# Will this change to a Trainium2 kernel pass its check?

The kernel runs 3 model parts in a row (ast, owsm, falcon3) on the 8 cores of one Trainium2 chip. It is written with Tile and Bass and kept as a source tree under src/, which a build step joins into one file. The check builds it, runs it in the instruction-level simulator with the race detector on, and compares the outputs with a reference. The source before the change passes.

## The change

~~~diff
--- a/src/ast/enter.py
+++ b/src/ast/enter.py
@@ -5,6 +5,8 @@
 BANK = 2
 def clear(k):
     k.pool.wait_ge(k.s.const, 3)
+    k.pool.memset(k.t.k[:], 0.0).then_inc(k.s.const, 1)
+    k.pool.wait_ge(k.s.const, 4)
     for layer in range(cfg.LAYERS):
         mem = k.pool.memset(getattr(k.t, f"a{layer}_o")[64:128, 1::2, :], 0.0)
     mem.then_inc(k.s.const, 1)
--- a/src/ast/layer.py
+++ b/src/ast/layer.py
@@ -6,30 +6,37 @@
 def wait_loads(k, engine, layer, first, count):
     for i in range(cfg.FIRST_LOAD + cfg.LOADS * layer + first, cfg.FIRST_LOAD + cfg.LOADS * layer + first + count):
         engine.wait_ge(k.s.ring[i % RING], 16 * (i // RING + 1))
-def fold_qkv(k, layer, pid):
+def _qkv(k, layer):
     t = k.t
+    at, g = cfg.bias_col(layer, 0), cfg.G_A + 6 * layer
+    return getattr(t, f"a{layer}_qkv"), t.vec0[:, g:g + 6], t.vec0[:, cfg.B_Q + layer:cfg.ROWS:2], t.bias[:, at:at + 3]
+def _up(k, layer):
+    t = k.t
+    at, g, own = cfg.bias_col(layer, 3), cfg.G_M + 6 * layer, cfg.B_UP + 3 * layer
+    return getattr(t, f"a{layer}_up"), t.vec0[:, g:g + 6], t.vec0[:, own:own + 3], t.bias[:, at:at + 3]
+def fold_products(k, layer, banks):
+    t = k.t
+    k.pe.wait_ge(k.s.pick, layer + 1)
+    b = cfg.B_A + 6 * layer
+    fold.products(k, _qkv(k, layer)[0], cfg.TILES, 3, t.vec0b[:, b:b + 6], banks[0])
+    wait_loads(k, k.pe, layer, cfg.UP, 1)
+    b = cfg.B_M + 6 * layer
+    fold.products(k, _up(k, layer)[0], cfg.TILES, 3, t.vec0b[:, b:b + 6], banks[1])
+def fold_finish(k, layer, banks):
+    for i, what in enumerate((_qkv, _up)):
+        w, gain, own, out = what(k, layer)
+        fold.finish(k, w, cfg.TILES, 3, gain, own, out, banks[i], 2 * layer + i)
+def pick(k, layer, pid):
     wait_loads(k, k.dve, layer, cfg.QKV, 3)
     enter.pick(k, layer, pid)
-    k.pe.wait_ge(k.s.pick, layer + 1)
-    at = cfg.bias_col(layer, 0)
-    a, b = cfg.G_A + 6 * layer, cfg.B_A + 6 * layer
-    fold.fold(k, getattr(t, f"a{layer}_qkv"), cfg.TILES, 3, t.vec0[:, a:a + 6], t.vec0b[:, b:b + 6],
-              t.vec0[:, cfg.B_Q + layer:cfg.ROWS:2], t.bias[:, at:at + 3], (3, 5)[layer], 2 * layer)
-def fold_up(k, layer):
-    t = k.t
-    wait_loads(k, k.pe, layer, cfg.UP, 1)
-    at = cfg.bias_col(layer, 3)
-    g, b, own = cfg.G_M + 6 * layer, cfg.B_M + 6 * layer, cfg.B_UP + 3 * layer
-    fold.fold(k, getattr(t, f"a{layer}_up"), cfg.TILES, 3, t.vec0[:, g:g + 6], t.vec0b[:, b:b + 6],
-              t.vec0[:, own:own + 3], t.bias[:, at:at + 3], (3, 5)[layer], 2 * layer + 1)
 def center(k, layer, c, half):
     at = 4 * layer + 2 * half + c + 1
-    norm.center(k, c, cfg.TILES, (4, 5)[c] if half == 0 else (6, 1)[c], 14 * layer + 7 * half, at, at, (0, 2)[half])
+    norm.center(k, c, cfg.TILES, (4, 5)[c] if half == 0 else (6, 1)[c], 14 * layer + 7 * half, at, at)
 def scale(k, layer, c, half):
     t = k.t
     e = cfg.EXCHANGES * layer + 4 * half + c
     norm.scale(k, c, cfg.TILES, (4, 5)[c] if half == 0 else (6, 1)[c], 14 * layer + 7 * half, t.eps[:, 0:1],
-               (t.an0, t.an1)[c], (t.ag0, t.ag1)[c], e, e - 4 if e >= 4 else None, (0, 2)[half])
+               (t.an0, t.an1)[c], (t.ag0, t.ag1)[c], e, e - 4 if e >= 4 else None)
 def carry(k, layer, half):
     at = (cfg.B_O, cfg.B_DOWN)[half] + 6 * layer
     for c in range(2):
@@ -43,33 +50,33 @@
     elif layer == 0:
         k.pe.wait_ge(s.fin, 3)
     project.project(k, c, getattr(t, f"a{layer}_qkv"), (t.ag0, t.ag1)[c], cfg.TILES, ((6, 7, 0), (1, 2, 3))[c], t.bias[:, at:at + 3],
-                    cfg.EXCHANGES * layer + c, 6 * layer, 4 * layer)
+                    cfg.EXCHANGES * layer + c, 6 * layer, 6 * layer)
 def attend(k, layer):
     t, s = k.t, k.s
     e = cfg.EXCHANGES * layer
     at = cfg.bias_col(layer, 2)
-    project.turn_v(k, 4, 4 * layer, layer)
+    project.turn_v(k, 4, 6 * layer, layer)
     mixes = (t.mixs0, t.mixs1)
     def send(c):
         mix = mixes[c][:].rearrange("p (s t) -> p s t", s=8)
         exchange.scatter(k, e + 2 + c, (t.mixg0, t.mixg1)[c][:], mix, "R p S t -> S p R t")
     for i in (2, 3, 6, 7):
         k.act.wait_ge(s.sent[i], 16 * layer)
-    attention.attention(k, t.bias[:, at:at + 1], 10 * layer, 2 * layer + 2, 4 * layer + 4, layer + 1,
+    attention.attention(k, t.bias[:, at:at + 1], 10 * layer, 2 * layer + 2, 6 * layer + 6, layer + 1,
                         lambda i: mixes[i // 3][:, i % 3 * 128:i % 3 * 128 + 128], {3: lambda: send(0), 5: lambda: send(1)},
-                        lambda step: None)
+                        lambda step: warm.warm(k, 7, 4 if step == 1 else 1))
 def mix_out(k, layer, c, tiles):
     t, s = k.t, k.s
     got, width = (t.mixg0, t.mixg1)[c], (48, 32)[c]
     mm = local.product(k, getattr(t, f"a{layer}_o"), got, 8, tiles, width, (7, 0)[c])
     if cfg.TILES - 1 in tiles:
         mm.then_inc(s.acc, 1)
-def between(k, layer):
+def between(k, layer, before, beside):
     s = k.s
     e = cfg.EXCHANGES * layer
     wait_loads(k, k.pe, layer, cfg.O_EVEN, 2)
-    warm.warm(k, 2, 8)
     k.pe.wait_ge(s.mix, 5 * layer + 5)
+    before()
     k.pe.wait_ge(s.arr[e + 2], 16)
     mix_out(k, layer, 0, range(0, 6))
     residual.add(k, 0, cfg.TILES, 7, 4 * layer + 1, 4 * layer + 1)
@@ -80,6 +87,8 @@
     mix_out(k, layer, 1, range(3, 6))
     residual.add(k, 1, cfg.TILES, 0, 4 * layer + 2, 4 * layer + 2)
     center(k, layer, 1, 1)
+    k.pe.wait_ge(s.res, 4 * layer + 3)
+    beside()
     scale(k, layer, 1, 1)
     carry(k, layer, 1)
     k.act.preload_act_table(AF.Gelu_apprx_tanh)
@@ -105,7 +114,7 @@
 def close_chunk(k, layer, c):
     mlp.sums(k, c, cfg.TILES, (2, 3)[c], cfg.EXCHANGES * layer + 6 + c)
     residual.add(k, c, cfg.TILES, (2, 3)[c], 4 * layer + 3 + c, 4 * layer + 3 + c)
-def layer(k, n, pid, late, ahead):
+def layer(k, n, late, before, beside, ahead):
     k.pe.wait_ge(k.s.da, 6 * n)
     k.pe.wait_ge(k.s.dd, 6 * n)
     for c in range(2):
@@ -115,13 +124,10 @@
         scale(k, n, c, 0)
     late()
     carry(k, n, 0)
-    if n == 0:
-        fold_qkv(k, 0, pid)
-        fold_up(k, 0)
     for c in range(2):
         project_chunk(k, n, c)
     attend(k, n)
-    between(k, n)
+    between(k, n, before, beside)
     ahead()
     for c in range(2):
         feed_chunk(k, n, c)
--- a/src/common/arena.py
+++ b/src/common/arena.py
@@ -31,7 +31,6 @@
     "ag0": (GATHER, [8, 6, 48], BF16),
     "ag1": (GATHER + 6144, [8, 6, 32], BF16),
     "q": (WORK, [640], BF16),
-    "k": (WORK + 1280, [640], BF16),
     "v": (WORK + 2560, [5, 128], BF16),
     "p": (WORK + 3840, [3, 640], BF16),
     "pt": (WORK + 7680, [3, 640], BF16),
@@ -44,6 +43,7 @@
     "hid": (WORK, [3, 640], BF16),
     "psrc0": (WORK + 3840, [8, 384], BF16),
     "psrc1": (WORK + 9984, [8, 256], BF16),
+    "k": (BRANCH + 20480, [2, 640], BF16),
     "vt": (INBOX, [640], BF16),
     "pdst0": (INBOX, [8, 384], BF16),
     "pdst1": (INBOX + 6144, [8, 256], BF16),
@@ -88,8 +88,8 @@
     "f_src": (BRANCH + 12512, [16, 96], BF16),
     "f_dst": (BRANCH + 15584, [2, 8, 96], BF16),
     "f_fin": (BRANCH + 18656, [2, 96], BF16),
-    "f_row": (BRANCH + 19040, [2, 128], BF16),
-    "f_all": (BRANCH + 19552, [8, 2, 128], BF16),
+    "f_row": (BRANCH + 23040, [2, 128], BF16),
+    "f_all": (BRANCH + 23552, [8, 2, 128], BF16),
     "f_gu0": (W_AST + 22528, [7, 2048], BF16),
     "f_gu1": (W_OWSM, [2, 2048], BF16),
     "f_gu2": (W_OWSM + 26624, [3, 2048], BF16),
--- a/src/common/attention.py
+++ b/src/common/attention.py
@@ -4,12 +4,11 @@
 HALF = 320
 def _scores(k, u, u0, posb):
     t, s = k.t, k.s
-    h = slice(u % 2 * 64, u % 2 * 64 + 64)
-    i = u // 2
+    h, i = u % 2, u // 2
     if u >= 2:
         k.pe.wait_ge(s.m if posb else s.p, u0 + u - 1)
     for half in range(2):
-        mm = k.pe.matmul(t.ps[:, u % 2 * 2 + half, 0:HALF], t.q[h, i * 128:(i + 1) * 128], t.k[h, half * HALF:(half + 1) * HALF],
+        mm = k.pe.matmul(t.ps[:, u % 2 * 2 + half, 0:HALF], t.q[:, i * 128:(i + 1) * 128], t.k[:, h, half * HALF:(half + 1) * HALF],
                          start=True, stop=True)
     mm.then_inc(s.s, 1)
 def _maximum(k, u, u0, posb):
--- a/src/common/fold.py
+++ b/src/common/fold.py
@@ -1,14 +1,13 @@
 from src.common.kit import OP
-def fold(k, w, tiles, parts, gain, bias, own, out, bank, i):
-    s, ps = k.s, k.t.ps
-    if i:
-        k.pe.wait_ge(s.fin, 2 * i - 1)
+def products(k, w, tiles, parts, bias, bank):
     for j in range(parts):
         for f in range(tiles):
-            mm = k.pe.matmul(ps[:, bank, j:j + 1], w[:, f, j * 128:(j + 1) * 128], bias[:, f:f + 1], start=f == 0, stop=f == tiles - 1)
-    mm.then_inc(s.fold, 1)
+            mm = k.pe.matmul(k.t.ps[:, bank, j:j + 1], w[:, f, j * 128:(j + 1) * 128], bias[:, f:f + 1], start=f == 0, stop=f == tiles - 1)
+    mm.then_inc(k.s.fold, 1)
+def finish(k, w, tiles, parts, gain, own, out, bank, i):
+    s = k.s
     k.dve.wait_ge(s.fold, i + 1)
-    k.dve.tensor_tensor(out, ps[:, bank, 0:parts], own, OP.add).then_inc(s.fin, 1)
+    k.dve.tensor_tensor(out, k.t.ps[:, bank, 0:parts], own, OP.add).then_inc(s.fin, 1)
     for f in range(tiles):
         mul = k.dve.tensor_scalar(w[:, f, :], w[:, f, :], gain[:, f:f + 1], None, OP.mult)
     mul.then_inc(s.fin, 1)
--- a/src/common/norm.py
+++ b/src/common/norm.py
@@ -1,7 +1,7 @@
-from src.common import exchange, warm
+from src.common import exchange
 from src.common.kit import AF, OP, WIDTH, bcast, own
 STEPS = 7
-def center(k, c, tiles, bank, n0, x0, r0, spare, src=None):
+def center(k, c, tiles, bank, n0, x0, r0, src=None):
     t, s = k.t, k.s
     w = WIDTH[c]
     total = t.ps[:, bank, 0:w]
@@ -10,7 +10,6 @@
     for f in range(tiles):
         mm = k.pe.matmul(total, t.ones[:], xb[:, f, :], start=f == 0, stop=f == tiles - 1)
     mm.then_inc(s.norm[c], 1)
-    warm.warm(k, spare, 3)
     k.dve.wait_ge(s.res, r0)
     k.dve.wait_ge(s.norm[c], n0 + 1)
     k.dve.scalar_tensor_tensor(d, bcast(total, 1, tiles), -1.0 / (tiles * 128), x, OP.mult, OP.add).then_inc(s.norm[c], 1)
@@ -20,7 +19,7 @@
     x, old = (own(a[:, 0:tiles, :], c) for a in (k.t.x, src or k.t.x))
     k.pool.wait_ge(k.s.norm[c], n0 + 2)
     k.pool.tensor_tensor(x, old, bcast(bias, 2, WIDTH[c]), OP.add).then_inc(k.s.bres, 1)
-def scale(k, c, tiles, bank, n0, eps, n, g, e, before, spare):
+def scale(k, c, tiles, bank, n0, eps, n, g, e, before):
     t, s = k.t, k.s
     w = WIDTH[c]
     total = t.ps[:, bank, 64:64 + w]
@@ -30,7 +29,6 @@
     for f in range(tiles):
         mm = k.pe.matmul(total, t.ones[:], sq[:, f, :], start=f == 0, stop=f == tiles - 1)
     mm.then_inc(s.norm[c], 1)
-    warm.warm(k, spare, 3)
     k.act.wait_ge(s.norm[c], n0 + 4)
     k.act.activation(log, total, AF.Ln, bias=eps, scale=1.0 / (tiles * 128)).then_inc(s.norm[c], 1)
     k.act.wait_ge(s.norm[c], n0 + 5)
--- a/src/common/project.py
+++ b/src/common/project.py
@@ -15,13 +15,15 @@
         q, got = t.q[:].rearrange("p (r t) -> p r t", t=OWN)[:, :, lo:lo + WIDTH[c]], blocks(got[:, ::-1], c)
     k.dve.tensor_scalar(q, got, bias[:, 0:1], 0.125, OP.add, OP.mult).then_inc(s.qin, 1)
     k.act.wait_ge(s.prj, j0 + 3 * c + 2)
-    k.act.activation(spread(t.k[:], c), blocks(t.ps[:, banks[1], 0:COLS[c]], c), AF.Identity, bias=bias[:, 1:2]).then_inc(s.kin, 1)
+    for h in range(2):
+        half = slice(64 * h, 64 * h + 64)
+        k.act.activation(spread(t.k[half, h, :], c), blocks(t.ps[half, banks[1], 0:COLS[c]], c), AF.Identity, bias=bias[half, 1:2]).then_inc(s.kin, 1)
     k.act.wait_ge(s.prj, j0 + 3 * c + 3)
     k.act.activation(spread(t.vt[:], c), blocks(t.ps[:, banks[2], 0:COLS[c]], c), AF.Copy).then_inc(s.kin, 1)
 def turn_v(k, bank, k0, v0):
     t, s = k.t, k.s
     ps = half_words(t, bank)[:, 0:640]
-    k.pe.wait_ge(s.kin, k0 + 4)
+    k.pe.wait_ge(s.kin, k0 + 6)
     for i in range(5):
         mm = k.pe.transpose(ps[:, i * 128:(i + 1) * 128], t.vt[:, i * 128:(i + 1) * 128], t.ident[:])
     mm.then_inc(s.vturn, 1)
--- a/src/owsm/config.py
+++ b/src/owsm/config.py
@@ -12,7 +12,7 @@
 ACC = BRES = 8
 NORM0 = 28
 FOLDS = 4
-PRJ, QIN, KIN, VIN = 12, 4, 8, 2
+PRJ, QIN, KIN, VIN = 12, 4, 12, 2
 UNITS = 20
 UP, DOWN = 12, 24
 
--- a/src/owsm/layer.py
+++ b/src/owsm/layer.py
@@ -16,8 +16,8 @@
 def first_norm(k, c):
     t = k.t
     k.dve.wait_ge(k.s.sent[5], 32)
-    norm.center(k, c, cfg.TILES, (4, 5)[c], cfg.NORM0, 9 + c, 8, 7, t.xb)
-    norm.scale(k, c, cfg.TILES, (4, 5)[c], cfg.NORM0, t.eps[:, 0:1], (t.on0, t.on1)[c], (t.og0, t.og1)[c], cfg.NORM + c, 12 + c, 7)
+    norm.center(k, c, cfg.TILES, (4, 5)[c], cfg.NORM0, 9 + c, 8, t.xb)
+    norm.scale(k, c, cfg.TILES, (4, 5)[c], cfg.NORM0, t.eps[:, 0:1], (t.on0, t.on1)[c], (t.og0, t.og1)[c], cfg.NORM + c, 12 + c)
 def projections(k):
     t, s = k.t, k.s
     for c in range(2):
@@ -49,7 +49,7 @@
             conv.merge_conv(k, 1, 1, 7, 1, ((s.wa, 1),))
     wait_loads(k, k.dve, cfg.POS, 2)
     bias = t.bias[:, cfg.QKV_BIAS + 2:cfg.QKV_BIAS + 3]
-    attention.attention(k, bias, cfg.UNITS, cfg.QIN + 2, cfg.KIN + 4, cfg.VIN + 1,
+    attention.attention(k, bias, cfg.UNITS, cfg.QIN + 2, cfg.KIN + 6, cfg.VIN + 1,
                         lambda i: t.mixs[:, 513 - 128 * i:641 - 128 * i], {5: lambda: att.send(k)}, lambda step: None, t.hank, beside)
 def merge_branches(k):
     t, s = k.t, k.s
@@ -67,8 +67,8 @@
 def second_norm(k, c):
     t = k.t
     merge.add(k, c, cfg.ACC + 1, cfg.BRES + 2)
-    norm.center(k, c, cfg.TILES, (6, 7)[c], cfg.NORM0 + 7, cfg.XB + 1 + c, cfg.RES + 1 + c, 4)
-    norm.scale(k, c, cfg.TILES, (6, 7)[c], cfg.NORM0 + 7, t.eps[:, 0:1], (t.on0, t.on1)[c], (t.og0, t.og1)[c], cfg.NORM_M + c, cfg.NORM + c, 4)
+    norm.center(k, c, cfg.TILES, (6, 7)[c], cfg.NORM0 + 7, cfg.XB + 1 + c, cfg.RES + 1 + c)
+    norm.scale(k, c, cfg.TILES, (6, 7)[c], cfg.NORM0 + 7, t.eps[:, 0:1], (t.on0, t.on1)[c], (t.og0, t.og1)[c], cfg.NORM_M + c, cfg.NORM + c)
 def feed_chunk(k, c):
     t, s = k.t, k.s
     if c == 0:
@@ -110,12 +110,13 @@
 def rest(k):
     t, s = k.t, k.s
     merge_branches(k)
+    setup.fold_products(k, 6, 3)
     for c in range(2):
         second_norm(k, c)
     for c in range(2):
         norm.carry(k, c, cfg.TILES, cfg.NORM0 + 7, t.vec1[:, cfg.B_MDOWN:cfg.B_MDOWN + 8])
     k.act.preload_act_table(AF.Silu)
-    setup.fold_weights(k, 6, 2)
+    setup.fold_finish(k, 6, 3)
     k.pe.wait_ge(s.fin, 13)
     warm.warm(k, 2, 8)
     feed_chunk(k, 0)
--- a/src/owsm/setup.py
+++ b/src/owsm/setup.py
@@ -19,16 +19,21 @@
     for i, at in enumerate((cfg.B_O, cfg.B_O, cfg.B_OUT, cfg.B_OUT)):
         op = k.dve.tensor_scalar(t.bmask[:, i, :], t.vec1[:, at:at + 8], t.edge[:, i % 2:i % 2 + 1], None, OP.mult)
     op.then_inc(k.s.dg, 1)
-def fold_weights(k, which, bank):
+def _parts(k, which):
     t = k.t
-    w, parts, gain, bias, own, out, first, count = {
+    return {
         4: (t.o_qkv, 3, cfg.G_A, cfg.B_A, cfg.B_Q, cfg.QKV_BIAS, cfg.QKV, 3),
         5: (t.o_in, 2, cfg.G_G, cfg.B_G, cfg.B_IN, cfg.IN_BIAS, cfg.IN, 1),
         6: (t.o_mup, 2, cfg.G_M, cfg.B_M, cfg.B_MUP, cfg.MUP_BIAS, cfg.MUP, 1),
     }[which]
+def fold_products(k, which, bank):
+    w, parts, _, bias, _, _, first, count = _parts(k, which)
     wait_loads(k, k.pe, first, count)
-    fold.fold(k, w, cfg.TILES, parts, t.vec1[:, gain:gain + 8], t.vec1b[:, bias:bias + 8], t.vec1[:, own:own + parts],
-              t.bias[:, out:out + parts], bank, which)
+    fold.products(k, w, cfg.TILES, parts, k.t.vec1b[:, bias:bias + 8], bank)
+def fold_finish(k, which, bank):
+    t = k.t
+    w, parts, gain, _, own, out, _, _ = _parts(k, which)
+    fold.finish(k, w, cfg.TILES, parts, t.vec1[:, gain:gain + 8], t.vec1[:, own:own + parts], t.bias[:, out:out + parts], bank, which)
 def diagonals(k):
     t = k.t
     for i in range(40):
--- a/src/schedule.py
+++ b/src/schedule.py
@@ -21,23 +21,27 @@
     k.y0 = nc.dram_tensor("y0_all", [640, 768], BF16)
     k.y1 = nc.dram_tensor("y1_all", [640, 1024], BF16)
     return k
-def prepare_second(k, pid):
-    ast_layer.fold_qkv(k, 1, pid)
-    ast_layer.fold_up(k, 1)
+def columns_of_owsm(k):
+    setup.columns(k, 4, ast_cfg.ROW_LOADS + owsm_cfg.ROW_LOADS, 3)
+def products_of_owsm(k):
+    setup.fold_products(k, 4, 7)
+    setup.fold_products(k, 5, 5)
 def prepare_owsm(k):
-    setup.columns(k, 5, ast_cfg.ROW_LOADS + owsm_cfg.ROW_LOADS, 3)
     setup.masks(k)
-    for i in (4, 5):
-        setup.fold_weights(k, i, 5)
+    setup.fold_finish(k, 4, 7)
+    setup.fold_finish(k, 5, 5)
     setup.diagonals(k)
 def end_section(k, i):
     for engine in (k.pe, k.act, k.dve, k.pool):
         engine.drain().then_inc(k.s.end[i], 1)
-def first_columns(k):
+def first_weights(k, pid):
+    ast_layer.pick(k, 0, pid)
     k.pe.wait_ge(k.s.rows, 16 * ast_cfg.ROW_LOADS)
     vectors.to_columns(k, k.t.rows0, ast_cfg.ROWS, 3, k.t.vec0, k.t.vec0b, 0)
     for engine in (k.pe, k.dve, k.pool):
         engine.wait_ge(k.s.vec, 3)
+    ast_layer.fold_products(k, 0, (3, 1))
+    ast_layer.fold_finish(k, 0, (3, 1))
 def start(k, pid, pid_dve):
     s = k.s
     stream.issue_rows(k, k.act, ast_plan.rows(k, pid))
@@ -46,9 +50,10 @@
     ast_enter.clear(k)
     ast_enter.enter(k)
     for engine in (k.pe, k.act, k.dve, k.pool):
-        engine.wait_ge(s.const, 4)
-    ast_layer.layer(k, 0, pid_dve, lambda: first_columns(k), lambda: prepare_second(k, pid_dve))
-    ast_layer.layer(k, 1, pid_dve, lambda: None, lambda: prepare_owsm(k))
+        engine.wait_ge(s.const, 5)
+    ast_layer.layer(k, 0, lambda: first_weights(k, pid_dve), lambda: ast_layer.pick(k, 1, pid_dve),
+                    lambda: ast_layer.fold_products(k, 1, (7, 5)), lambda: ast_layer.fold_finish(k, 1, (7, 5)))
+    ast_layer.layer(k, 1, lambda: None, lambda: columns_of_owsm(k), lambda: products_of_owsm(k), lambda: prepare_owsm(k))
     owsm_layer.begin(k)
 def gates(k):
     s = k.s
@@ -92,9 +97,9 @@
         every(*small, *heads, *own, *mlp, "vec*", "edge", "bmask", "rows*", "an*", "ag*", "mixs0", "mixs1", "mixg0", "mixg1", "xrow", "stage",
               "yrow", "a0_*", "a1_*", "on*", "og*", "mixs", "bsrc", "diag", "hank", "o_qkv", "o_in", "o_mup", "o_mdown", "o_out", "o_o"),
         every(*small, *heads, "edge", "bmask", "vec2", "yrow", "og*", "mixs", "mixg", "bsrc", "bdst", "cg", "gu", "gated", "pair", "gstat", "sb", "wpair",
-              "hank", "diag", "mdiag", "o_qkv", "o_in", "o_out", "o_merge", "f_gu0") + [k.y0[:, :]],
+              "hank", "diag", "mdiag", "o_qkv", "o_in", "o_out", "o_merge", "f_gu0", "f_gu1") + [k.y0[:, :]],
         every(*small, *own, *mlp, "vec1b", "edge", "bmask", "on*", "og*", "mixg", "pair", "wpair", "mdiag", "o_o", "o_merge", "o_mup", "o_mdown",
-              "f_gu1", "f_gu2", "f_gu3", "f_part", "f_got", "f_tile", "f_y"),
+              "f_gu2", "f_gu3", "f_part", "f_got", "f_tile", "f_y"),
         every("ident", "ones", "vec2", "eps", "ps", "x", "xb", "pdst*", "yrow", "f_y", "f_h", "f_sq", "f_log", "f_rms", "f_gate", "f_act", "f_up", "f_hid",
               "f_gu*", "f_down") + [k.y1[:, :]],
         every("ident", "ps", "f_hid", "f_down", "f_tile", "f_src", "f_dst", "f_fin", "f_row", "f_all"),
--- a/src/traffic.py
+++ b/src/traffic.py
@@ -21,15 +21,16 @@
     sp, s = k.sp, k.s
     loads = owsm_plan.loads(k)
     sp.wait_ge(s.arr[18], 16)
-    nxt = stream.issue(k, loads[10:11], nxt)
+    nxt = stream.issue(k, loads[10:12], nxt)
     sp.wait_ge(s.arr[20], 16)
-    nxt = stream.issue(k, loads[11:12] + f3_plan.gate_up(k, 0, 7), nxt)
+    sp.wait_ge(s.prj, 18)
+    nxt = stream.issue(k, f3_plan.gate_up(k, 0, 9), nxt)
     sp.wait_ge(s.arr[16], 16)
     return nxt
 def rest(k, nxt):
     sp, s = k.sp, k.s
     sp.wait_ge(s.arr[21], 16)
-    nxt = stream.issue(k, f3_plan.gate_up(k, 7, 12), nxt)
+    nxt = stream.issue(k, f3_plan.gate_up(k, 9, 12), nxt)
     sp.wait_ge(s.arr[24], 16)
     return stream.issue(k, f3_plan.gate_up(k, 12, 16), nxt)
 def gates(k, nxt):
~~~

## Review

The change moves tile k, splits the bias folds into products and finish, and drops the warm-up products of the norms. Where do k, BRANCH, WORK, INBOX and their byte neighbours lie in src/common/arena.py?

~~~text
$ cat -n src/common/arena.py | sed -n '1,80p'
1	from types import SimpleNamespace
2	from src.common.kit import BF16, F32
3	SMALL, OWN_AT, GATHER, WORK, INBOX, BRANCH, W_AST, W_OWSM, SIZE = 0, 4608, 13568, 23808, 38016, 48256, 76128, 128352, 212608
4	PLACES = {
5	    "ident": (0, [128], BF16),
6	    "ones": (256, [128], BF16),
7	    "vec0": (512, [84], F32),
8	    "vec0b": (864, [84], BF16),
9	    "vec1": (1056, [104], F32),
10	    "vec1b": (1472, [104], BF16),
11	    "vec2": (1696, [104], F32),
12	    "bias": (2112, [32], F32),
13	    "edge": (2240, [4], F32),
14	    "eps": (2272, [2], F32),
15	    "rows0": (2304, [128], BF16),
16	    "rows1": (2560, [128], BF16),
17	    "rows2": (2816, [128], BF16),
18	    "nmax": (3072, [4], F32),
19	    "rsum": (3104, [4], F32),
20	    "rinv": (3136, [4], F32),
21	    "lnv": (3168, [88], F32),
22	    "rstd": (3520, [88], F32),
23	    "mixq": (3872, [2, 128], BF16),
24	    "bmask": (4384, [4, 8], F32),
25	    "x": (OWN_AT, [8, 80], F32),
26	    "c": (OWN_AT + 2560, [8, 80], F32),
27	    "sq": (OWN_AT + 5120, [8, 80], BF16),
28	    "xb": (OWN_AT + 6400, [8, 80], BF16),
29	    "an0": (OWN_AT + 7680, [6, 48], BF16),
30	    "an1": (OWN_AT + 8256, [6, 32], BF16),
31	    "ag0": (GATHER, [8, 6, 48], BF16),
32	    "ag1": (GATHER + 6144, [8, 6, 32], BF16),
33	    "q": (WORK, [640], BF16),
34	    "k": (WORK + 1280, [640], BF16),
35	    "v": (WORK + 2560, [5, 128], BF16),
36	    "p": (WORK + 3840, [3, 640], BF16),
37	    "pt": (WORK + 7680, [3, 640], BF16),
38	    "mixs0": (WORK + 11520, [384], BF16),
39	    "mixs1": (WORK + 12288, [256], BF16),
40	    "mixg0": (WORK + 12864, [8, 48], BF16),
41	    "mixg1": (WORK + 13632, [8, 32], BF16),
42	    "mixs": (WORK + 11520, [642], BF16),
43	    "mixg": (WORK + 12864, [8, 82], BF16),
44	    "hid": (WORK, [3, 640], BF16),
45	    "psrc0": (WORK + 3840, [8, 384], BF16),
46	    "psrc1": (WORK + 9984, [8, 256], BF16),
47	    "vt": (INBOX, [640], BF16),
48	    "pdst0": (INBOX, [8, 384], BF16),
49	    "pdst1": (INBOX + 6144, [8, 256], BF16),
50	    "xrow": (BRANCH, [768], BF16),
51	    "stage": (BRANCH + 1536, [6, 3, 192], BF16),
52	    "yrow": (BRANCH + 10464, [1024], BF16),
53	    "on0": (OWN_AT + 7680, [8, 48], BF16),
54	    "on1": (OWN_AT + 8448, [8, 32], BF16),
55	    "og0": (GATHER, [8, 8, 48], BF16),
56	    "og1": (GATHER + 6144, [8, 8, 32], BF16),
57	    "cg": (INBOX + 1280, [8, 86], F32),
58	    "gu": (INBOX + 4032, [8, 86], BF16),
59	    "gated": (INBOX + 5408, [8, 82], BF16),
60	    "pair": (INBOX + 6720, [16, 82], BF16),
61	    "gstat": (INBOX + 9344, [2, 86], F32),
62	    "sb": (BRANCH, [2, 640], F32),
63	    "bsrc": (BRANCH + 5120, [2, 646], BF16),
64	    "bdst": (BRANCH + 7712, [8, 2, 86], BF16),
65	    "hank": (BRANCH + 12512, [2, 1152], BF16),
66	    "wpair": (BRANCH + 25312, [16, 80], BF16),
67	    "diag": (W_AST, [40, 128], BF16),
68	    "mdiag": (W_AST + 10240, [48, 128], BF16),
69	    "o_qkv": (W_OWSM, [8, 384], BF16),
70	    "o_in": (W_OWSM + 6144, [8, 256], BF16),
71	    "o_o": (W_OWSM + 10240, [8, 1024], BF16),
72	    "o_out": (W_OWSM + 26624, [8, 1024], BF16),
73	    "o_merge": (W_OWSM + 43008, [16, 1024], BF16),
74	    "o_mup": (W_OWSM + 75776, [8, 256], BF16),
75	    "o_mdown": (W_OWSM + 79872, [2, 1024], BF16),
76	    "f_part": (BRANCH, [8, 96], BF16),
77	    "f_got": (BRANCH + 1536, [8, 96], BF16),
78	    "f_tile": (BRANCH + 3072, [96], BF16),
79	    "f_y": (GATHER, [8, 96], BF16),
80	    "f_h": (GATHER + 1536, [16, 96], BF16),
~~~

The lines placed BRANCH at byte 48256 up to W_AST at 76128, hank at BRANCH+12512 and wpair at BRANCH+25312, while the new k takes BRANCH+20480 to +23040. Which further tiles lie in BRANCH, and how does the arena hand bytes out?

~~~text
$ cat -n src/common/arena.py | sed -n '80,119p'
80	    "f_h": (GATHER + 1536, [16, 96], BF16),
81	    "f_sq": (GATHER + 4608, [8, 96], BF16),
82	    "f_log": (GATHER + 6144, [96], F32),
83	    "f_rms": (GATHER + 6528, [96], F32),
84	    "f_gate": (BRANCH + 3264, [2, 192], F32),
85	    "f_act": (BRANCH + 4800, [2, 192], F32),
86	    "f_up": (BRANCH + 6336, [2, 192], F32),
87	    "f_hid": (BRANCH + 7872, [8, 96], BF16),
88	    "f_src": (BRANCH + 12512, [16, 96], BF16),
89	    "f_dst": (BRANCH + 15584, [2, 8, 96], BF16),
90	    "f_fin": (BRANCH + 18656, [2, 96], BF16),
91	    "f_row": (BRANCH + 19040, [2, 128], BF16),
92	    "f_all": (BRANCH + 19552, [8, 2, 128], BF16),
93	    "f_gu0": (W_AST + 22528, [7, 2048], BF16),
94	    "f_gu1": (W_OWSM, [2, 2048], BF16),
95	    "f_gu2": (W_OWSM + 26624, [3, 2048], BF16),
96	    "f_gu3": (W_OWSM + 10240, [4, 2048], BF16),
97	    "f_down": (W_OWSM + 43008, [8, 2048], BF16),
98	    "a0_qkv": (W_AST, [6, 384], BF16),
99	    "a0_o": (W_AST + 4608, [8, 768], BF16),
100	    "a0_up": (W_AST + 16896, [6, 384], BF16),
101	    "a0_down": (W_AST + 21504, [3, 768], BF16),
102	    "a1_qkv": (W_AST + 26112, [6, 384], BF16),
103	    "a1_o": (W_AST + 30720, [8, 768], BF16),
104	    "a1_up": (W_AST + 43008, [6, 384], BF16),
105	    "a1_down": (W_AST + 47616, [3, 768], BF16),
106	}
107	def place(nc):
108	    nc.alloc_sbuf_tensor("slab", [128, SIZE // 2], BF16)
109	    start = nc.sbuf_base - SIZE
110	    t = SimpleNamespace()
111	    for name, (offset, shape, dtype) in PLACES.items():
112	        setattr(t, name, nc.alloc_sbuf_tensor_at(name, [128, *shape], dtype, offset=start + offset))
113	    t.ps = nc.alloc_psum_tensor("banks", [128, 8, 512], F32)
114	    return t
115	def half_words(t, bank):
116	    return t.ps[:, bank, :].bitcast(BF16)
117	def touched(t, *names):
118	    hit = lambda name: any(name == x or x.endswith("*") and name.startswith(x[:-1]) for x in names)
119	    return [x[:] for name, x in vars(t).items() if hit(name)]
~~~

The arena placed tiles at fixed offsets, with f_fin ending at BRANCH+19040. f_gu1 lies at W_OWSM, the same bytes as o_qkv and the start of o_in, and the change loads it in the branches section. What do the unchanged traffic lines load at each point, and after which waits?

~~~text
$ cat -n src/traffic.py | sed -n '1,38p'
1	from src.ast import plan as ast_plan
2	from src.common import stream
3	from src.falcon3 import plan as f3_plan
4	from src.owsm import plan as owsm_plan
5	def ast(k, pid):
6	    sp, s = k.sp, k.s
7	    first, second, owsm = ast_plan.loads(k, 0), ast_plan.loads(k, 1), owsm_plan.loads(k)
8	    nxt = stream.issue(k, ast_plan.x_load(k) + first[0:4], 0)
9	    sp.wait_ge(s.arr[1], 16)
10	    nxt = stream.issue(k, first[4:7], nxt)
11	    sp.wait_ge(s.pick, 1)
12	    nxt = stream.issue(k, second[0:6], nxt)
13	    sp.wait_ge(s.arr[5], 16)
14	    nxt = stream.issue(k, second[6:7] + owsm[0:4], nxt)
15	    sp.wait_ge(s.arr[9], 16)
16	    stream.issue_rows(k, sp, owsm_plan.rows(k, pid))
17	    nxt = stream.issue(k, owsm[4:9], nxt)
18	    sp.wait_ge(s.arr[13], 16)
19	    return stream.issue(k, owsm[9:10], nxt)
20	def branches(k, nxt):
21	    sp, s = k.sp, k.s
22	    loads = owsm_plan.loads(k)
23	    sp.wait_ge(s.arr[18], 16)
24	    nxt = stream.issue(k, loads[10:11], nxt)
25	    sp.wait_ge(s.arr[20], 16)
26	    nxt = stream.issue(k, loads[11:12] + f3_plan.gate_up(k, 0, 7), nxt)
27	    sp.wait_ge(s.arr[16], 16)
28	    return nxt
29	def rest(k, nxt):
30	    sp, s = k.sp, k.s
31	    sp.wait_ge(s.arr[21], 16)
32	    nxt = stream.issue(k, f3_plan.gate_up(k, 7, 12), nxt)
33	    sp.wait_ge(s.arr[24], 16)
34	    return stream.issue(k, f3_plan.gate_up(k, 12, 16), nxt)
35	def gates(k, nxt):
36	    k.sp.wait_ge(k.s.arr[29], 16)
37	    stream.issue(k, f3_plan.down(k), nxt)
38	    k.sp.wait_ge(k.s.arr[27], 16)
~~~

Traffic gates most of the loads on arr counts, and o_qkv and o_in are read on the compute side. Which instructions of src/owsm/layer.py read o_qkv and o_in, and which prj counts follow them?

~~~text
$ cat -n src/owsm/layer.py | sed -n '1,80p'
1	from src.common import attention, mlp, norm, outlet, project, residual, warm
2	from src.common.kit import AF, EXP_SET, OP, own
3	from src.falcon3 import enter as f3
4	from src.owsm import att, branch, conv, merge, setup
5	from src.owsm import config as cfg
6	from src.owsm.setup import wait_loads
7	def enter(k, c, bank, sums_exchange):
8	    t, s = k.t, k.s
9	    mlp.sums(k, c, 6, bank, sums_exchange)
10	    k.dve.wait_ge(s.bres, 7 + c)
11	    k.dve.wait_ge(s.acc, 7 + c)
12	    w = (48, 32)[c]
13	    got = t.ps[:, bank, 0:6 * w].rearrange("p (f t) -> p f t", t=w)
14	    k.dve.tensor_tensor(own(t.xb[:, 0:6, :], c), got, own(t.x[:, 0:6, :], c), OP.add)
15	    k.dve.tensor_tensor(own(t.xb[:, 6:8, :], c), got[:, 0:2, :], own(t.x[:, 0:2, :], c), OP.add).then_inc(s.xb, 1)
16	def first_norm(k, c):
17	    t = k.t
18	    k.dve.wait_ge(k.s.sent[5], 32)
19	    norm.center(k, c, cfg.TILES, (4, 5)[c], cfg.NORM0, 9 + c, 8, 7, t.xb)
20	    norm.scale(k, c, cfg.TILES, (4, 5)[c], cfg.NORM0, t.eps[:, 0:1], (t.on0, t.on1)[c], (t.og0, t.og1)[c], cfg.NORM + c, 12 + c, 7)
21	def projections(k):
22	    t, s = k.t, k.s
23	    for c in range(2):
24	        branch.inputs(k, c)
25	    k.act.preload_act_table_set(EXP_SET)
26	    branch.send(k)
27	    for c in range(2):
28	        if c:
29	            k.pe.wait_ge(s.gelu, 2)
30	        project.project(k, c, t.o_qkv, (t.og0, t.og1)[c], cfg.TILES, ((0, 1, 2), (5, 6, 7))[c], t.bias[:, cfg.QKV_BIAS:cfg.QKV_BIAS + 3],
31	                        cfg.NORM + c, cfg.PRJ, cfg.KIN, True)
32	def attend(k):
33	    t, s = k.t, k.s
34	    project.turn_v(k, 7, cfg.KIN, cfg.VIN)
35	    k.pe.wait_ge(s.gelu, 4)
36	    def beside(step):
37	        if step == 1:
38	            branch.center(k)
39	        if step == 2:
40	            branch.scale(k)
41	        if step in (5, 6):
42	            conv.convolve(k, step - 5)
43	        if step in (8, 9):
44	            wait_loads(k, k.pe, cfg.OUT, 1)
45	            conv.output(k, step - 8)
46	        if step == 11:
47	            conv.merge_conv(k, 1, 0, 7, 0, ((s.loc, 2), (s.dg, 3)))
48	        if step == 12:
49	            conv.merge_conv(k, 1, 1, 7, 1, ((s.wa, 1),))
50	    wait_loads(k, k.dve, cfg.POS, 2)
51	    bias = t.bias[:, cfg.QKV_BIAS + 2:cfg.QKV_BIAS + 3]
52	    attention.attention(k, bias, cfg.UNITS, cfg.QIN + 2, cfg.KIN + 4, cfg.VIN + 1,
53	                        lambda i: t.mixs[:, 513 - 128 * i:641 - 128 * i], {5: lambda: att.send(k)}, lambda step: None, t.hank, beside)
54	def merge_branches(k):
55	    t, s = k.t, k.s
56	    wait_loads(k, k.pe, cfg.MERGE, 2)
57	    k.pe.wait_ge(s.mix, cfg.UNITS // 2 + 5)
58	    k.pe.wait_ge(s.wa, 2)
59	    merge.product(k, 1)
60	    wait_loads(k, k.pe, cfg.O, 1)
61	    for r in range(2):
62	        att.output(k, r)
63	    for r in range(2):
64	        conv.merge_conv(k, 0, r, (4, 5)[r], 2 + r, ((s.att, r + 1),))
65	    k.pe.wait_ge(s.wa, 4)
66	    merge.product(k, 0)
67	def second_norm(k, c):
68	    t = k.t
69	    merge.add(k, c, cfg.ACC + 1, cfg.BRES + 2)
70	    norm.center(k, c, cfg.TILES, (6, 7)[c], cfg.NORM0 + 7, cfg.XB + 1 + c, cfg.RES + 1 + c, 4)
71	    norm.scale(k, c, cfg.TILES, (6, 7)[c], cfg.NORM0 + 7, t.eps[:, 0:1], (t.on0, t.on1)[c], (t.og0, t.og1)[c], cfg.NORM_M + c, cfg.NORM + c, 4)
72	def feed_chunk(k, c):
73	    t, s = k.t, k.s
74	    if c == 0:
75	        k.pe.wait_ge(s.fin, 14)
76	        wait_loads(k, k.pe, cfg.MDOWN, 1)
77	    mlp.up(k, c, t.o_mup, (t.og0, t.og1)[c], cfg.TILES, cfg.HIDDEN, AF.Silu, t.bias[:, cfg.MUP_BIAS:cfg.MUP_BIAS + 2], cfg.NORM_M + c, cfg.UP + 2 * c)
78	    if c == 0:
79	        k.pe.wait_ge(s.norm[1], cfg.NORM0 + 14)
80	        for engine in (k.act, k.dve):
~~~

The layer showed both branch.inputs calls before the project calls with o_qkv, from count cfg.PRJ, but o_in is not named there. Which lines over src/ name o_qkv, o_in, f_gu or wait on prj, so that f_gu1's new write has all its rivals listed?

~~~text
$ grep -rnE 'o_qkv|o_in\b|f_gu|s\.prj|wpair|f_row|f_all|gate_up' src
src/traffic.py:26:    nxt = stream.issue(k, loads[11:12] + f3_plan.gate_up(k, 0, 7), nxt)
src/traffic.py:32:    nxt = stream.issue(k, f3_plan.gate_up(k, 7, 12), nxt)
src/traffic.py:34:    return stream.issue(k, f3_plan.gate_up(k, 12, 16), nxt)
src/schedule.py:93:              "yrow", "a0_*", "a1_*", "on*", "og*", "mixs", "bsrc", "diag", "hank", "o_qkv", "o_in", "o_mup", "o_mdown", "o_out", "o_o"),
src/schedule.py:94:        every(*small, *heads, "edge", "bmask", "vec2", "yrow", "og*", "mixs", "mixg", "bsrc", "bdst", "cg", "gu", "gated", "pair", "gstat", "sb", "wpair",
src/schedule.py:95:              "hank", "diag", "mdiag", "o_qkv", "o_in", "o_out", "o_merge", "f_gu0") + [k.y0[:, :]],
src/schedule.py:96:        every(*small, *own, *mlp, "vec1b", "edge", "bmask", "on*", "og*", "mixg", "pair", "wpair", "mdiag", "o_o", "o_merge", "o_mup", "o_mdown",
src/schedule.py:97:              "f_gu1", "f_gu2", "f_gu3", "f_part", "f_got", "f_tile", "f_y"),
src/schedule.py:99:              "f_gu*", "f_down") + [k.y1[:, :]],
src/schedule.py:100:        every("ident", "ps", "f_hid", "f_down", "f_tile", "f_src", "f_dst", "f_fin", "f_row", "f_all"),
src/schedule.py:132:        store(k, out, t.f_all[0:96, :, half, :])
src/common/arena.py:66:    "wpair": (BRANCH + 25312, [16, 80], BF16),
src/common/arena.py:69:    "o_qkv": (W_OWSM, [8, 384], BF16),
src/common/arena.py:70:    "o_in": (W_OWSM + 6144, [8, 256], BF16),
src/common/arena.py:91:    "f_row": (BRANCH + 19040, [2, 128], BF16),
src/common/arena.py:92:    "f_all": (BRANCH + 19552, [8, 2, 128], BF16),
src/common/arena.py:93:    "f_gu0": (W_AST + 22528, [7, 2048], BF16),
src/common/arena.py:94:    "f_gu1": (W_OWSM, [2, 2048], BF16),
src/common/arena.py:95:    "f_gu2": (W_OWSM + 26624, [3, 2048], BF16),
src/common/arena.py:96:    "f_gu3": (W_OWSM + 10240, [4, 2048], BF16),
src/common/project.py:10:        mm.then_inc(s.prj, 1)
src/common/project.py:11:    k.dve.wait_ge(s.prj, j0 + 3 * c + 1)
src/common/project.py:17:    k.act.wait_ge(s.prj, j0 + 3 * c + 2)
src/common/project.py:19:    k.act.wait_ge(s.prj, j0 + 3 * c + 3)
src/owsm/layer.py:30:        project.project(k, c, t.o_qkv, (t.og0, t.og1)[c], cfg.TILES, ((0, 1, 2), (5, 6, 7))[c], t.bias[:, cfg.QKV_BIAS:cfg.QKV_BIAS + 3],
src/owsm/setup.py:25:        4: (t.o_qkv, 3, cfg.G_A, cfg.B_A, cfg.B_Q, cfg.QKV_BIAS, cfg.QKV, 3),
src/owsm/setup.py:26:        5: (t.o_in, 2, cfg.G_G, cfg.B_G, cfg.B_IN, cfg.IN_BIAS, cfg.IN, 1),
src/owsm/merge.py:9:                mm = k.pe.matmul(t.ps[:, bank, f * 80:f * 80 + 80], t.o_merge[:, i, at:at + 128], t.wpair[:, i, :],
src/owsm/plan.py:30:    out = [(t.o_qkv[:, :, i * 128:(i + 1) * 128], tiles("w_" + name)) for i, name in enumerate("qkv")]
src/owsm/plan.py:31:    out.append((t.o_in[:], tiles("w_in")))
src/owsm/conv.py:47:    k.act.copy(t.wpair[:, lo:lo + 4, :], _tiles(t, bank, 80)).then_inc(s.wa, 1)
src/owsm/branch.py:12:            mm = k.pe.matmul(t.ps[:, banks[j], 0:COLS[c]], t.o_in[:, f, j * 128:(j + 1) * 128], g[:, :, f, :],
src/falcon3/down.py:43:    k.dve.tensor_copy(out=t.f_row[0:N, half, :], in_=ps).then_inc(s.fo, 1)
src/falcon3/down.py:45:    exchange.gather(k, cfg.OUT + half, t.f_all[0:N, :, half, :], t.f_row[0:N, half, :], "R p c -> S p R c")
src/falcon3/config.py:3:GROUPS = (("f_gu0", 0, 7), ("f_gu1", 7, 9), ("f_gu2", 9, 12), ("f_gu3", 12, 16))
src/falcon3/plan.py:9:def gate_up(k, lo, hi):
~~~

The list shows o_qkv handed to project, o_in read at src/owsm/branch.py line 12, both tiles named for the folds at src/owsm/setup.py lines 25 and 26, and prj waits at three lines of project.py. Which banks and fin waits do projections, between and feeding have in src/ast/layer.py?

~~~text
$ cat -n src/ast/layer.py | sed -n '27,106p'
27	    norm.center(k, c, cfg.TILES, (4, 5)[c] if half == 0 else (6, 1)[c], 14 * layer + 7 * half, at, at, (0, 2)[half])
28	def scale(k, layer, c, half):
29	    t = k.t
30	    e = cfg.EXCHANGES * layer + 4 * half + c
31	    norm.scale(k, c, cfg.TILES, (4, 5)[c] if half == 0 else (6, 1)[c], 14 * layer + 7 * half, t.eps[:, 0:1],
32	               (t.an0, t.an1)[c], (t.ag0, t.ag1)[c], e, e - 4 if e >= 4 else None, (0, 2)[half])
33	def carry(k, layer, half):
34	    at = (cfg.B_O, cfg.B_DOWN)[half] + 6 * layer
35	    for c in range(2):
36	        norm.carry(k, c, cfg.TILES, 14 * layer + 7 * half, k.t.vec0[:, at:at + 6])
37	def project_chunk(k, layer, c):
38	    t, s = k.t, k.s
39	    at = cfg.bias_col(layer, 0)
40	    if c == 0:
41	        k.pe.wait_ge(s.fin, 4 * layer + 2)
42	        warm.warm(k, 6, 6)
43	    elif layer == 0:
44	        k.pe.wait_ge(s.fin, 3)
45	    project.project(k, c, getattr(t, f"a{layer}_qkv"), (t.ag0, t.ag1)[c], cfg.TILES, ((6, 7, 0), (1, 2, 3))[c], t.bias[:, at:at + 3],
46	                    cfg.EXCHANGES * layer + c, 6 * layer, 4 * layer)
47	def attend(k, layer):
48	    t, s = k.t, k.s
49	    e = cfg.EXCHANGES * layer
50	    at = cfg.bias_col(layer, 2)
51	    project.turn_v(k, 4, 4 * layer, layer)
52	    mixes = (t.mixs0, t.mixs1)
53	    def send(c):
54	        mix = mixes[c][:].rearrange("p (s t) -> p s t", s=8)
55	        exchange.scatter(k, e + 2 + c, (t.mixg0, t.mixg1)[c][:], mix, "R p S t -> S p R t")
56	    for i in (2, 3, 6, 7):
57	        k.act.wait_ge(s.sent[i], 16 * layer)
58	    attention.attention(k, t.bias[:, at:at + 1], 10 * layer, 2 * layer + 2, 4 * layer + 4, layer + 1,
59	                        lambda i: mixes[i // 3][:, i % 3 * 128:i % 3 * 128 + 128], {3: lambda: send(0), 5: lambda: send(1)},
60	                        lambda step: None)
61	def mix_out(k, layer, c, tiles):
62	    t, s = k.t, k.s
63	    got, width = (t.mixg0, t.mixg1)[c], (48, 32)[c]
64	    mm = local.product(k, getattr(t, f"a{layer}_o"), got, 8, tiles, width, (7, 0)[c])
65	    if cfg.TILES - 1 in tiles:
66	        mm.then_inc(s.acc, 1)
67	def between(k, layer):
68	    s = k.s
69	    e = cfg.EXCHANGES * layer
70	    wait_loads(k, k.pe, layer, cfg.O_EVEN, 2)
71	    warm.warm(k, 2, 8)
72	    k.pe.wait_ge(s.mix, 5 * layer + 5)
73	    k.pe.wait_ge(s.arr[e + 2], 16)
74	    mix_out(k, layer, 0, range(0, 6))
75	    residual.add(k, 0, cfg.TILES, 7, 4 * layer + 1, 4 * layer + 1)
76	    center(k, layer, 0, 1)
77	    k.pe.wait_ge(s.arr[e + 3], 16)
78	    mix_out(k, layer, 1, range(0, 3))
79	    scale(k, layer, 0, 1)
80	    mix_out(k, layer, 1, range(3, 6))
81	    residual.add(k, 1, cfg.TILES, 0, 4 * layer + 2, 4 * layer + 2)
82	    center(k, layer, 1, 1)
83	    scale(k, layer, 1, 1)
84	    carry(k, layer, 1)
85	    k.act.preload_act_table(AF.Gelu_apprx_tanh)
86	def feed_chunk(k, layer, c):
87	    t, s = k.t, k.s
88	    at = cfg.bias_col(layer, 3)
89	    if c == 0:
90	        k.pe.wait_ge(s.fin, 4 * layer + 4)
91	        warm.warm(k, 2, 6)
92	    mlp.up(k, c, getattr(t, f"a{layer}_up"), (t.ag0, t.ag1)[c], cfg.TILES, cfg.HIDDEN, AF.Gelu_apprx_tanh, t.bias[:, at:at + 3],
93	           cfg.EXCHANGES * layer + 4 + c, 6 * layer + 3 * c)
94	    if c == 0:
95	        wait_loads(k, k.pe, layer, cfg.DOWN, 1)
96	        k.pe.wait_ge(s.norm[1], 14 * layer + 14)
97	        k.pe.wait_ge(s.fin, (7, 11)[layer])
98	        for engine in (k.act, k.dve):
99	            engine.wait_ge(s.sent[2], 16 * layer + 16)
100	            engine.wait_ge(s.sent[3], 16 * layer + 16)
101	    else:
102	        k.act.preload_act_table_set(EXP_SET)
103	    mlp.down(k, c, getattr(t, f"a{layer}_down"), cfg.TILES, cfg.HIDDEN, 6 * layer + 3 * c + 3, 12 * layer)
104	    mlp.send(k, c, cfg.TILES, 12 * layer, cfg.EXCHANGES * layer + 6 + c)
105	def close_chunk(k, layer, c):
106	    mlp.sums(k, c, cfg.TILES, (2, 3)[c], cfg.EXCHANGES * layer + 6 + c)
~~~

layer.py waits fin 7 or 11 only before mlp.down. Does mlp.up write bank 7 or 5 before the new fold_finish has read them?

~~~text
$ cat -n src/common/mlp.py | sed -n '1,50p'
1	from src.common import exchange
2	from src.common.kit import AF, COLS, FIRST, WIDTH, blocks
3	UP = (2, 3, 4)
4	RING = (5, 6, 7, 0, 1)
5	def up(k, c, w, g, tiles, hidden, func, bias, e, u0):
6	    t, s = k.t, k.s
7	    k.pe.wait_ge(s.arr[e], 16)
8	    for h in range(hidden):
9	        for f in range(tiles):
10	            mm = k.pe.matmul(t.ps[:, UP[h], 0:COLS[c]], w[:, f, h * 128:(h + 1) * 128], g[:, :, f, :], start=f == 0, stop=f == tiles - 1)
11	        mm.then_inc(s.up, 1)
12	    for h in range(hidden):
13	        k.act.wait_ge(s.up, u0 + h + 1)
14	        k.act.activation(t.hid[:, h, FIRST[c]:FIRST[c] + COLS[c]], t.ps[:, UP[h], 0:COLS[c]], func, bias=bias[:, h:h + 1]).then_inc(s.act, 1)
15	def down(k, c, w, tiles, hidden, a0, d0):
16	    t, s = k.t, k.s
17	    width = tiles * WIDTH[c]
18	    src = (t.psrc0, t.psrc1)[c][:, :, 0:width]
19	    k.pe.wait_ge(s.act, a0)
20	    for f in range(tiles):
21	        d = c * tiles + f
22	        bank = RING[d % 5]
23	        if d >= 5:
24	            k.pe.wait_ge(s.dd if (d - 5) % 2 else s.da, d0 // 2 + (d - 5) // 2 + 1)
25	        for h in range(hidden):
26	            mm = k.pe.matmul(t.ps[:, bank, 0:COLS[c]], w[:, h, f * 128:(f + 1) * 128], t.hid[:, h, FIRST[c]:FIRST[c] + COLS[c]],
27	                             start=h == 0, stop=h == hidden - 1)
28	        mm.then_inc(s.down, 1)
29	        out = src[:, :, f * WIDTH[c]:(f + 1) * WIDTH[c]]
30	        got = blocks(t.ps[:, bank, 0:COLS[c]], c)
31	        if d % 2:
32	            k.dve.wait_ge(s.down, d0 + d + 1)
33	            k.dve.tensor_copy(out=out, in_=got).then_inc(s.dd, 1)
34	        else:
35	            k.act.wait_ge(s.down, d0 + d + 1)
36	            k.act.activation(out, got, AF.Copy).then_inc(s.da, 1)
37	def send(k, c, tiles, d0, e):
38	    t, s = k.t, k.s
39	    width = tiles * WIDTH[c]
40	    d = (c + 1) * tiles
41	    k.pool.wait_ge(s.da, d0 // 2 + (d + 1) // 2)
42	    k.pool.wait_ge(s.dd, d0 // 2 + d // 2)
43	    exchange.scatter(k, e, (t.pdst0, t.pdst1)[c][:, :, 0:width], (t.psrc0, t.psrc1)[c][:, :, 0:width], "R p S c -> S p R c")
44	def sums(k, c, tiles, bank, e):
45	    t, s = k.t, k.s
46	    width = tiles * WIDTH[c]
47	    k.pe.wait_ge(s.arr[e], 16)
48	    for r in range(8):
49	        mm = k.pe.matmul(t.ps[:, bank, 0:width], t.ident[:], (t.pdst0, t.pdst1)[c][:, r, 0:width], start=r == 0, stop=r == 7)
50	    mm.then_inc(s.acc, 1)
~~~

mlp.up writes banks 2, 3, 4 and down starts at bank 5 after the fin 7 or 11 wait. In which order does src/ast/plan.py list the layer loads, and does the UP load of layer 1 lie in second[0:6] or behind the arr 5 wait in src/traffic.py line 13?

~~~text
$ cat -n src/ast/plan.py | sed -n '1,32p'
1	from concourse import bass
2	from src.ast import config as cfg
3	def shards():
4	    eight, four = ("core_a", "core_b", "hbm"), ("core_a", "core_b")
5	    out = {"ast_x": (eight, None), "ast_w_up": (None, None, eight), "ast_b_up": (None, eight), "ast_w_down": (None, eight, None)}
6	    for name in ("q", "k", "v"):
7	        out["ast_w_" + name] = (None, None, four)
8	        out["ast_b_" + name] = (None, four)
9	    return out
10	def rows(k, pid):
11	    ins, r = k.ins, k.t.rows0
12	    out = []
13	    for name, at in (("g_a", cfg.G_A), ("b_a", cfg.B_A), ("b_o", cfg.B_O), ("g_m", cfg.G_M), ("b_m", cfg.B_M), ("b_down", cfg.B_DOWN)):
14	        out.append((r[at:at + 12, :], ins["ast_" + name][:, :].rearrange("l (f p) -> (l f) p", p=128)))
15	    out.append((r[cfg.B_UP:cfg.B_UP + 6, :], ins["ast_b_up"][:, :].rearrange("l (f p) -> (l f) p", p=128)))
16	    for i, name in enumerate(("b_q", "b_k", "b_v")):
17	        for h, col in enumerate(((pid % 2) * 128, 64)):
18	            at = cfg.B_Q + 2 * i
19	            out.append((r[at:at + 2, h * 64:h * 64 + 64], ins["ast_" + name][:, bass.ds(col, 64)]))
20	    return out
21	def x_load(k):
22	    return [(k.t.xrow[0:80, :], k.ins["ast_x"][:, :])]
23	def loads(k, layer):
24	    ins, t = k.ins, k.t
25	    o, up, down = (getattr(t, f"a{layer}_{name}") for name in ("o", "up", "down"))
26	    rows_o = ins["ast_w_o"][layer].rearrange("(j r) c -> r j c", r=192)
27	    out = [(t.stage[:, :, i, :], ins["ast_w_" + name][layer].rearrange("(f p) c -> p f c", p=128)) for i, name in enumerate("qkv")]
28	    out.append((up[:], ins["ast_w_up"][layer].rearrange("(f p) c -> p f c", p=128)))
29	    out.append((o[:, 0::2, :], rows_o[0:128]))
30	    out.append((o[0:64, 1::2, :], rows_o[128:192]))
31	    out.append((down[:], ins["ast_w_down"][layer].rearrange("(f p) c -> p f c", p=128)))
32	    return out
~~~

UP is index 3, inside second[0:6] after pick 1. Which engines does enter.py use for clear, enter and pick, and which tiles do they read and write?

~~~text
$ cat -n src/ast/enter.py | sed -n '1,27p'
1	from concourse import bass
2	from src.ast import config as cfg
3	from src.common.arena import half_words
4	from src.common.kit import OWN, own
5	BANK = 2
6	def clear(k):
7	    k.pool.wait_ge(k.s.const, 3)
8	    for layer in range(cfg.LAYERS):
9	        mem = k.pool.memset(getattr(k.t, f"a{layer}_o")[64:128, 1::2, :], 0.0)
10	    mem.then_inc(k.s.const, 1)
11	def enter(k):
12	    t, s = k.t, k.s
13	    ps = half_words(t, BANK)[:, 0:cfg.TILES * OWN].rearrange("p (f t) -> p f t", t=OWN)
14	    k.pe.wait_ge(s.const, 2)
15	    k.pe.wait_ge(s.ring[0], 16)
16	    for f in range(cfg.TILES):
17	        mm = k.pe.transpose(ps[:, f, :], t.xrow[0:OWN, f * 128:(f + 1) * 128], t.ident[0:OWN, 0:OWN])
18	    mm.then_inc(s.turn, 1)
19	    k.dve.wait_ge(s.turn, 1)
20	    for c in range(2):
21	        k.dve.tensor_copy(out=own(t.xb[:, 0:cfg.TILES, :], c), in_=own(ps, c)).then_inc(s.xb, 1)
22	        k.dve.tensor_copy(out=own(t.x[:, 0:cfg.TILES, :], c), in_=own(ps, c)).then_inc(s.res, 1)
23	def pick(k, layer, pid):
24	    t, s = k.t, k.s
25	    w = getattr(t, f"a{layer}_qkv")[:].rearrange("p f (i c) -> p f i c", i=3)
26	    k.dve.tensor_copy(out=w[:, :, :, 0:64], in_=t.stage[:, :, :, bass.ds((pid % 2) * 128, 64)])
27	    k.dve.tensor_copy(out=w[:, :, :, 64:128], in_=t.stage[:, :, :, 64:128]).then_inc(s.pick, 1)
~~~

enter raises res twice, so 4*layer+3 is the add of chunk 0 that reads bank 7; const counts stand at 3 before clear. Where does the rest of src/owsm/layer.py order the fin 12 wait, the projections and merge_branches?

~~~text
$ cat -n src/owsm/layer.py | sed -n '72,133p'
72	def feed_chunk(k, c):
73	    t, s = k.t, k.s
74	    if c == 0:
75	        k.pe.wait_ge(s.fin, 14)
76	        wait_loads(k, k.pe, cfg.MDOWN, 1)
77	    mlp.up(k, c, t.o_mup, (t.og0, t.og1)[c], cfg.TILES, cfg.HIDDEN, AF.Silu, t.bias[:, cfg.MUP_BIAS:cfg.MUP_BIAS + 2], cfg.NORM_M + c, cfg.UP + 2 * c)
78	    if c == 0:
79	        k.pe.wait_ge(s.norm[1], cfg.NORM0 + 14)
80	        for engine in (k.act, k.dve):
81	            engine.wait_ge(s.sent[cfg.MIX % 8], 16 * (cfg.MIX // 8 + 1))
82	    mlp.down(k, c, t.o_mdown, cfg.TILES, cfg.HIDDEN, cfg.UP + 2 * c + 2, cfg.DOWN)
83	    k.dve.wait_ge(s.da, cfg.DOWN // 2 + 4 * c + 4)
84	    k.dve.wait_ge(s.dd, cfg.DOWN // 2 + 4 * c + 4)
85	    k.dve.wait_ge(s.bres, cfg.BRES + 4)
86	def close_chunk(k, c):
87	    mlp.sums(k, c, cfg.TILES, (2, 3)[c], cfg.SUMS + c)
88	    residual.add(k, c, cfg.TILES, (2, 3)[c], cfg.ACC + 2 + c, cfg.BRES + 4)
89	def begin(k):
90	    k.pe.wait_ge(k.s.da, 12)
91	    k.pe.wait_ge(k.s.dd, 12)
92	    for c in range(2):
93	        enter(k, c, (2, 3)[c], 14 + c)
94	        first_norm(k, c)
95	    for c in range(2):
96	        norm.carry(k, c, cfg.TILES, cfg.NORM0, k.t.vec1[:, cfg.B_MERGE:cfg.B_MERGE + 8], k.t.xb)
97	    outlet.rows(k, 6, 6, cfg.XB, 1, 0)
98	    k.act.preload_act_table(AF.Gelu_apprx_tanh)
99	    setup.pads(k)
100	def branches(k):
101	    s = k.s
102	    k.pe.wait_ge(s.fin, 12)
103	    k.pe.wait_ge(s.row, 1)
104	    warm.warm(k, 6, 8)
105	    setup.merge_diagonals(k)
106	    projections(k)
107	    k.pool.wait_ge(s.arr[cfg.BRANCH + 1], 16)
108	    outlet.send(k, 6, k.y0, 16, 0)
109	    attend(k)
110	def rest(k):
111	    t, s = k.t, k.s
112	    merge_branches(k)
113	    for c in range(2):
114	        second_norm(k, c)
115	    for c in range(2):
116	        norm.carry(k, c, cfg.TILES, cfg.NORM0 + 7, t.vec1[:, cfg.B_MDOWN:cfg.B_MDOWN + 8])
117	    k.act.preload_act_table(AF.Silu)
118	    setup.fold_weights(k, 6, 2)
119	    k.pe.wait_ge(s.fin, 13)
120	    warm.warm(k, 2, 8)
121	    feed_chunk(k, 0)
122	    mlp.send(k, 0, cfg.TILES, cfg.DOWN, cfg.SUMS)
123	    f3.part(k, 1)
124	    feed_chunk(k, 1)
125	    f3.part(k, 0)
126	    f3.part(k, 2)
127	    f3.send(k)
128	    mlp.send(k, 1, cfg.TILES, cfg.DOWN, cfg.SUMS + 1)
129	    k.act.preload_act_table_set(EXP_SET)
130	    f3.gather(k)
131	def output(k):
132	    outlet.rows(k, cfg.TILES, 7, cfg.XB + 4, 2, 1)
133	    outlet.send(k, cfg.TILES, k.y1, 27, 1)
~~~

branches waits fin 12 before projections. Which bank does att.output use, and does it or its reader hold bank 3 when the o_mup fold writes it?

~~~text
$ cat -n src/owsm/att.py | sed -n '1,18p'
1	from src.common import exchange, local
2	from src.common.kit import OP, bcast, windows
3	from src.owsm import config as cfg
4	WIDE = 82
5	BANKS = (2, 3)
6	def send(k):
7	    exchange.scatter(k, cfg.MIX, k.t.mixg[:], windows(k.t.mixs[:], 80, WIDE), "R p S t -> S p R t")
8	def output(k, r):
9	    t, s = k.t, k.s
10	    k.pe.wait_ge(s.arr[cfg.MIX], 16)
11	    local.product(k, t.o_o, t.mixg, 8, range(4 * r, 4 * r + 4), WIDE, BANKS[r], 4 * r).then_inc(s.at, 1)
12	    ps = t.ps[:, BANKS[r], 0:4 * WIDE].rearrange("p (f t) -> p f t", t=WIDE)
13	    out, own = t.pair[:, 4 * r:4 * r + 4, :], t.vec1[:, cfg.B_O + 4 * r:cfg.B_O + 4 * r + 4]
14	    k.dve.wait_ge(s.at, r + 1)
15	    k.dve.tensor_tensor(out[:, :, 1:81], ps[:, :, 1:81], bcast(own, 2, 80), OP.add)
16	    for i, col in enumerate((0, 81)):
17	        op = k.dve.scalar_tensor_tensor(out[:, :, col], ps[:, :, col], t.edge[:, i:i + 1], t.bmask[:, i, 4 * r:4 * r + 4], OP.mult, OP.add)
18	    op.then_inc(s.att, 1)
~~~

att.output uses banks 2 and 3 and its DVE reader raises att, which merge_conv awaits. Is the o_in product of src/owsm/branch.py line 12 in inputs, ahead of the project calls on PE?

~~~text
$ cat -n src/owsm/branch.py | sed -n '1,59p'
1	from src.common import exchange
2	from src.common.kit import AF, COLS, OP, bcast, blocks, spread, windows
3	from src.owsm import config as cfg
4	BANK = 7
5	WIDE = 86
6	def inputs(k, c):
7	    t, s = k.t, k.s
8	    banks, g = ((6, 7), (3, 4))[c], (t.og0, t.og1)[c]
9	    k.pe.wait_ge(s.arr[cfg.NORM + c], 16)
10	    for j in range(2):
11	        for f in range(cfg.TILES):
12	            mm = k.pe.matmul(t.ps[:, banks[j], 0:COLS[c]], t.o_in[:, f, j * 128:(j + 1) * 128], g[:, :, f, :],
13	                             start=f == 0, stop=f == cfg.TILES - 1)
14	        mm.then_inc(s.gin, 1)
15	    for j in range(2):
16	        k.act.wait_ge(s.gin, 2 * c + j + 1)
17	        k.act.activation(spread(t.bsrc[:, j, 3:643], c), blocks(t.ps[:, banks[j], 0:COLS[c]], c), AF.Gelu_apprx_tanh,
18	                         bias=t.bias[:, cfg.IN_BIAS + j:cfg.IN_BIAS + j + 1]).then_inc(s.gelu, 1)
19	def send(k):
20	    t, s = k.t, k.s
21	    k.pool.wait_ge(s.pad, 1)
22	    k.pool.wait_ge(s.gelu, 4)
23	    for j in range(2):
24	        exchange.scatter(k, cfg.BRANCH + j, t.bdst[:, :, j, :], windows(t.bsrc[:, j, :], 80, WIDE), "R p S c -> S p R c")
25	def _gate(t):
26	    return t.bdst[:, 4:8, :, :].rearrange("p r j c -> p (r j) c")
27	def center(k):
28	    t, s = k.t, k.s
29	    total = t.ps[:, BANK, 0:WIDE]
30	    for j in range(2):
31	        k.pe.wait_ge(s.arr[cfg.BRANCH + j], 16)
32	    for f in range(8):
33	        mm = k.pe.matmul(total, t.ones[:], _gate(t)[:, f, :], start=f == 0, stop=f == 7)
34	    mm.then_inc(s.gs, 1)
35	    k.dve.wait_ge(s.gs, 1)
36	    k.dve.scalar_tensor_tensor(t.cg[:], bcast(total, 1, 8), -1.0 / 1024, _gate(t), OP.mult, OP.add).then_inc(s.gs, 1)
37	    k.act.wait_ge(s.gs, 2)
38	    k.act.activation(t.gu[:], t.cg[:], AF.Square).then_inc(s.gs, 1)
39	def scale(k):
40	    t, s = k.t, k.s
41	    total = t.ps[:, BANK, 128:128 + WIDE]
42	    k.pe.wait_ge(s.gs, 3)
43	    for f in range(8):
44	        mm = k.pe.matmul(total, t.ones[:], t.gu[:, f, :], start=f == 0, stop=f == 7)
45	    mm.then_inc(s.gs, 1)
46	    k.act.wait_ge(s.gs, 4)
47	    k.act.activation(t.gstat[:, 0, :], total, AF.Ln, bias=t.eps[:, 0:1], scale=1.0 / 1024).then_inc(s.gs, 1)
48	    k.act.wait_ge(s.gs, 5)
49	    k.act.activation(t.gstat[:, 1, :], t.gstat[:, 0, :], AF.Exp, scale=-0.5).then_inc(s.gs, 1)
50	    k.dve.wait_ge(s.gs, 6)
51	    k.dve.tensor_tensor(t.gu[:], t.cg[:], bcast(t.gstat[:, 1, :], 1, 8), OP.mult).then_inc(s.gs, 1)
52	    k.pool.wait_ge(s.gs, 7)
53	    for f in range(8):
54	        op = k.pool.tensor_scalar(t.gu[:, f, :], t.gu[:, f, :], t.vec1[:, cfg.G_S + f:cfg.G_S + f + 1], t.vec1[:, cfg.B_S + f:cfg.B_S + f + 1],
55	                                  OP.mult, OP.add)
56	    op.then_inc(s.gs, 1)
57	    k.pool.wait_ge(s.gs, 8)
58	    k.pool.tensor_scalar(t.gu[:, :, 0:3], t.gu[:, :, 0:3], t.edge[:, 0:1], None, OP.mult)
59	    k.pool.tensor_scalar(t.gu[:, :, 83:86], t.gu[:, :, 83:86], t.edge[:, 1:2], None, OP.mult).then_inc(s.gs, 1)
~~~

The o_in products stand in inputs, ahead of project on PE. One question stays for the run: does the changed kernel pass the build, the simulator and the comparison?

## Verdict

1. Tile k moves to BRANCH+20480..23040, between f_fin (ends 19040) and wpair (25312); the arena shows no overlap. Pool zeroes it, and start waits const 5.
2. kin rises by 3 per chunk; turn_v and attention wait for 6 per layer, and KIN is 12. q fills 128 partitions, and zero halves preserve the scores.
3. fold.py loses its fin wait. Layer 0 uses banks 3 and 1; project waits fin 2 and 3. Banks 7 and 5 are written after res 4*layer+3 (enter gives 2), the add of chunk 0, so bank 7 has been read. mlp.up uses banks 2, 3, 4; down waits fin 7 or 11.
4. o_mup uses bank 3 after att 2 is awaited by merge_conv.
5. Deadlock weighs heavily: UP is index 3, loaded in second[0:6] after pick 1; owsm[0:4] follows arr 5 and rows follow arr 9, all earlier than their new waits.
6. The heaviest risk is f_gu1 over o_qkv and o_in. PE runs both inputs before project; prj 18 = 12+6 follows the last read. fin 12 orders DVE's folds.

Forecast: passes.

## The check

~~~text
tile_stack_ast_owsm_falcon3.py: 36 modules, 1505 lines
Relative error of output 0 in the simulator: 4.131e-03
Relative error of output 1 in the simulator: 5.190e-03
Relative error of output 2 in the simulator: 6.160e-03
1 passed
~~~

## What the pass rests on

The changed kernel passed with relative errors of 4.131e-03 to 6.160e-03. The prj 18 wait on SP ahead of f_gu1 is the candidate for what the pass rests on. Which exchange numbers does the owsm config give, so that arr 20 can be placed against the o_qkv products?

~~~text
$ grep -rnE . src/owsm/config.py
1:TILES = 8
2:HIDDEN = 2
3:G_A, B_A, B_O, G_G, B_G, G_S, B_S, B_OUT, B_MERGE, G_M, B_M, B_MDOWN = range(0, 96, 8)
4:B_IN, B_MUP, B_Q, ROWS1 = 96, 98, 100, 103
5:TAPS, MERGE_TAPS, F3_G, ROWS2 = 0, 40, 88, 104
6:ROW_LOADS = 12 + 2 + 3 + 2 + 1 + 1
7:QKV_BIAS, IN_BIAS, MUP_BIAS = 12, 15, 17
8:FIRST_LOAD = 15
9:QKV, IN, POS, MUP, MDOWN, OUT, O, MERGE, LOADS = 0, 3, 4, 6, 7, 8, 9, 10, 12
10:NORM, BRANCH, MIX, NORM_M, SUMS = 17, 19, 21, 23, 25
11:RES, XB = 8, 10
12:ACC = BRES = 8
13:NORM0 = 28
14:FOLDS = 4
15:PRJ, QIN, KIN, VIN = 12, 4, 12, 2
16:UNITS = 20
17:UP, DOWN = 12, 24
~~~

Where in lib/concourse does the race detector stand?

~~~text
$ grep -rnE 'RaceCondition|vector.?clock|race_detect|happens.before' lib/concourse
(library or docs, not printed)
~~~

The owsm config gave NORM 17, BRANCH 19 and PRJ 12, so arr 20 is the second branch exchange. The grep over lib/concourse pointed to lib/concourse/race_detector.pyi, lines 2 to 141. Do those lines say whether order or time decides a race?

~~~text
$ cat -n lib/concourse/race_detector.pyi | sed -n '1,80p'
(library or docs, not printed)
~~~

Order likely decides. Apart from the prj 18 wait of SP, no other path from project is seen. Does its removal make the detector report o_qkv against the load of f_gu1?

The wait for prj 18 in traffic.branches keeps SP from loading f_gu1, whose bytes cover o_qkv and the start of o_in, until PE has finished the last o_qkv product of chunk 1. The wait on arr 20 follows branch.send, which awaits gelu 4 and so orders the o_in products, but not the project calls that follow them on PE. Without the prj wait, the load of f_gu1 is unordered with reads of o_qkv, and the race detector should raise a RaceCondition.

~~~diff
--- a/src/traffic.py
+++ b/src/traffic.py
@@ -23,7 +23,6 @@
     sp.wait_ge(s.arr[18], 16)
     nxt = stream.issue(k, loads[10:12], nxt)
     sp.wait_ge(s.arr[20], 16)
-    sp.wait_ge(s.prj, 18)
     nxt = stream.issue(k, f3_plan.gate_up(k, 0, 9), nxt)
     sp.wait_ge(s.arr[16], 16)
     return nxt
~~~

The build should succeed; the simulator run should end with a data race, likely a RaceCondition between a PE matmul in src/common/project.py reading o_qkv and the SP load writing f_gu1 from src/common/stream.py.

~~~text
tile_stack_ast_owsm_falcon3.py: 36 modules, 1504 lines
E   concourse.bass_interp.WorkerRaceCondition: Worker process crashed during simulation: 1 (exit code 1), 2 (exit code 1), 3 (exit code 1), 4 (exit code 1), 5 (exit code 1), 6 (exit code 1), 7 (exit code 1), 8 (exit code 1)
E   Worker 1 raised bass_rust.RaceCondition: Single-core race (core 0)
E   WRITE(timed_kernel/f_gu1_183) without proper synchronization with prior op READ(timed_kernel/o_qkv_158) which is PE instruction #1070, but this WRITE is only synchronized with PE instructions through #1045. The current op is SDMA packets on HWDGE queue of SP (qSPDynamicHW) engines 0,1,2,3,4,5,6,7,8,9,10,11,12,13,14,15 (#56 on engine 0).
E   Prior Instruction I-2393 :  PE Matmult wait:S[arrive18]>=16 out=[dt.float32@banks_set+2560:[[4096, 128], [1, 256]]] in=[dt.bfloat16@timed_kernel/og1_145_set:[[2048, 128], [256, 8], [1, 32]], dt.bfloat16@timed_kernel/o_qkv_158_set:[[3072, 128], [1, 128]]] start_tensor_calc=True stop_tensor_calc=False tile_size=(128, 128) tile_position=(0, 0)  layer=timed_kernel
E   Current Instruction I-2250 :  SP DMACopy wait:S[ring11]>=32 out=[dt.bfloat16@timed_kernel/f_gu1_183_set:[[4096, 128], [2048, 2], [1, 1024]]] in=[dt.bfloat16@falcon3_w_gate_set+917504:[[1024, 128], [131072, 2], [1, 1024]]] queue=qSPDynamicHW mode=Copy oob_is_err=True cce_op=AluOpType.bypass single_packet=False ant_dge_precooked=True  update:S[ring11]+=16 layer=timed_kernel
E   Prior READ AP: PhysicalAccessPattern(ap=[[3072, 128], [1, 128]], offset=0, dtype=dt.bfloat16, dynamic_ap_info=None, memref='timed_kernel/o_qkv_158', memsetref='timed_kernel/o_qkv_158_set', shape_register=None, bass_ap=None)
E   Current WRITE AP: PhysicalAccessPattern(ap=[[4096, 128], [2048, 2], [1, 1024]], offset=0, dtype=dt.bfloat16, dynamic_ap_info=None, memref='timed_kernel/f_gu1_183', memsetref='timed_kernel/f_gu1_183_set', shape_register=None, bass_ap=None)
E   Shadow view of prior READ:716
E   Shadow view of current WRITE:1171
E   Prior Instruction Traceback:
E     File "test_sim_stack_ast_owsm_falcon3.py", line 1161, in test_tile_stack_ast_owsm_falcon3
E       _rtest()
E     File "test_sim_stack_ast_owsm_falcon3.py", line 867, in test_tile_stack_ast_owsm_falcon3
E       _ret = tile_stack_ast_owsm_falcon3_kernel(tc, ins, outs)
E     File "src/main.py:8, in tile_stack_ast_owsm_falcon3_kernel
E       schedule__run(tc, ins, outs)
E     File "src/schedule.py:118, in schedule__run
E       owsm_layer__branches(k)
E     File "src/owsm/layer.py:106, in owsm_layer__branches
E       owsm_layer__projections(k)
E     File "src/owsm/layer.py:30, in owsm_layer__projections
E       common_project__project(k, c, t.o_qkv, (t.og0, t.og1)[c], owsm_config__TILES, ((0, 1, 2), (5, 6, 7))[c], t.bias[:, owsm_config__QKV_BIAS:owsm_config__QKV_BIAS + 3],
E     File "src/common/project.py:8, in common_project__project
E       mm = k.pe.matmul(t.ps[:, banks[part], 0:common_kit__COLS[c]], w[:, f, part * 128:(part + 1) * 128], g[:, :, f, :],
E   Current Instruction Traceback:
E     File "test_sim_stack_ast_owsm_falcon3.py", line 1161, in test_tile_stack_ast_owsm_falcon3
E       _rtest()
E     File "test_sim_stack_ast_owsm_falcon3.py", line 867, in test_tile_stack_ast_owsm_falcon3
E       _ret = tile_stack_ast_owsm_falcon3_kernel(tc, ins, outs)
E     File "src/main.py:8, in tile_stack_ast_owsm_falcon3_kernel
E       schedule__run(tc, ins, outs)
E     File "src/schedule.py:117, in schedule__run
E       nxt = traffic__branches(k, nxt)
E     File "src/traffic.py:26, in traffic__branches
E       nxt = common_stream__issue(k, falcon3_plan__gate_up(k, 0, 9), nxt)
E     File "src/common/stream.py:6, in common_stream__issue
E       k.sp.dma_start(out=dst, in_=src).then_inc(k.s.ring[i % common_stream__RING], 16)
E   caused by RuntimeError: in instruction I-2250: OpDebugInfo(OpDebugInfoData { op_name: None, tensorizer_id: None, filename: Some("tile_stack_ast_owsm_falcon3.py"), lineno: Some(77), bass_funcname: Some("common_stream__issue"), kernel_name: Some("test_tile_stack_ast_owsm_falcon3:timed_kernel"), 
E   (The other workers' errors are in this exception's `raised`, and on stderr.)
1 failed
~~~

## Why

The changed src/traffic.py loads f_gu1 in branches, onto W_OWSM bytes that src/common/arena.py also gives to o_qkv. The added SP wait for prj 18 is met by PRJ 12 plus three increments per chunk in src/common/project.py, after the last o_qkv product. Without it, the run raised RaceCondition: the f_gu1 write was synchronized with PE instructions through #1045, while the o_qkv read was #1070. The runs do not isolate the moved k, the new fold banks or the kin counts.

The f_gu1 load failed behind arr 20 and a ring wait, where arr 20 follows the o_in products but not the last o_qkv products, and held behind a wait that follows those reads: arr 21 (MIX, sent from attention) in rest before the change, prj 18 in branches after it.

Read before the verdict: src/common/arena.py:1-80, src/common/arena.py:80-119, src/traffic.py:1-38, src/owsm/layer.py:1-80, src/ast/layer.py:27-106, src/common/mlp.py:1-50, src/ast/plan.py:1-32, src/ast/enter.py:1-27, src/owsm/layer.py:72-133, src/owsm/att.py:1-18, src/owsm/branch.py:1-59.
